# Will this change to a Trainium2 kernel pass its check?

The kernel runs 3 model parts in a row (bertl, olmo1, exaone) on the 8 cores of one Trainium2 chip. It is written with Tile and Bass and kept as a source tree under src/, which a build step joins into one file. The check builds it, runs it in the instruction-level simulator with the race detector on, and compares the outputs with a reference. The source before the change passes.

## The change

~~~diff
--- a/src/common/arena.py
+++ b/src/common/arena.py
@@ -127,6 +127,8 @@
     "gate3": (78336, [128, 4, 16], F32),
     "one_row": (67712, [1, 128], F32),
 }
+def share(k, a, b):
+    return k.span[a][0] < k.span[b][1] and k.span[b][0] < k.span[a][1]
 def place(k):
     nc = k.nc
     base = (nc.sbuf_base + 31) // 32 * 32
@@ -139,5 +141,6 @@
             for n in shape[1:]:
                 size *= n
             assert start + at + size <= end, name
+            k.span[name] = (start + at, start + at + size)
             k.t[name] = nc.alloc_sbuf_tensor_at(name, shape, dtype, offset=base + start + at)
 
--- a/src/common/kit.py
+++ b/src/common/kit.py
@@ -9,7 +9,7 @@
         self.tc, self.nc, self.ins, self.outs = tc, tc.nc, ins, outs
         self.pe, self.act, self.dve = tc.nc.tensor, tc.nc.scalar, tc.nc.vector
         self.pool, self.sp = tc.nc.gpsimd, tc.nc.sync
-        self.t, self.dram, self.named = {}, {}, {}
+        self.t, self.span, self.dram, self.named = {}, {}, {}, {}
     def sem(self, name):
         if name not in self.named:
             self.named[name] = self.tc.alloc_semaphore(name, fresh=name.startswith("r_"))
--- a/src/exaone/ffn.py
+++ b/src/exaone/ffn.py
@@ -1,5 +1,5 @@
 from src.common.banks import work
-from src.common.kit import ACT, ALU
+from src.common.kit import ACT, ALU, EXP_LN
 from src.common.stream import fetched, rows_view, slot
 from src.exaone import plan
 from src.order import base
@@ -20,6 +20,7 @@
     ps = k.bank[b][:, :128].rearrange("p (z i b) -> p z i b", z=2, i=4)
     k.act.wait_ge(k.ready[b], r + 1)
     k.act.activation(k.t["gate3"][:], ps[:, 0], ACT.Silu).then_inc(k.sem("e_gate"))
+    k.act.preload_act_table_set(EXP_LN)
     k.dve.wait_ge(k.sem("e_gate"), 1)
     k.dve.tensor_tensor(k.t["hid3"][:], k.t["gate3"][:], ps[:, 1], ALU.mult).then_inc(k.free[b])
 
--- a/src/exaone/project_out.py
+++ b/src/exaone/project_out.py
@@ -1,7 +1,7 @@
 from src.common.banks import emptied, filled, work
 from src.common.norms import rsqrt
 from src.common.exchange import ARRIVED, gather
-from src.common.kit import ACT, ALU, X, over_tiles, over_tokens
+from src.common.kit import ACT, ALU, EXP_LN, X, over_tiles, over_tokens
 from src.common.stream import fetched, rows_view, slot
 from src.exaone import plan
 from src.exaone.config import EPS, GA
@@ -57,6 +57,7 @@
     k.dve.tensor_tensor(t3[:], t3[:], over_tokens(k.t["e_vec"][:, gain : gain + 16], 16), ALU.mult).then_inc(k.sem("e_t3"))
     k.dve.wait_ge(k.sem("e_t3"), nth + 1)
 def sum_attention(k):
+    k.act.preload_act_table_set(EXP_LN)
     summed(k, "x31", k.t["o3e"], "r_e_o", 0)
 def sum_ffn(k):
     summed(k, "fin", k.t["d3e"], "r_e_d", 1)
--- a/src/exaone/query.py
+++ b/src/exaone/query.py
@@ -1,7 +1,7 @@
 from src.common.banks import emptied, filled, work
 from src.common.exchange import ARRIVED, gather
 from src.common.norms import rsqrt
-from src.common.kit import ACT, ALU, over_tiles
+from src.common.kit import ACT, ALU, EXP_LN, over_tiles
 from src.common.stream import fetched, rows_view, slot
 from src.exaone import plan
 from src.exaone.config import EPS
@@ -47,6 +47,7 @@
     k.pe.wait_ge(k.sem("e_sq"), 1)
     k.pe.wait_ge(k.free[b], r)
     k.pe.matmul(k.bank[b][:, :48], k.t["mean64"][:], k.t["qf_sq"][:], start=True, stop=True).then_inc(k.ready[b])
+    k.act.preload_act_table_set(EXP_LN)
     rsqrt(k, k.bank[b][:, :48], root[:, 0], root[:, 1], k.t["eps"][:, EPS : EPS + 1], (k.ready[b], r + 1), k.free[b], (k.free[b], r + 1), k.sem("e_root"))
     k.dve.wait_ge(k.sem("e_root"), 1)
     k.dve.tensor_tensor(qf, qf, root[:, 1], ALU.mult).then_inc(k.sem("e_qf"))
--- a/src/exaone/softmax.py
+++ b/src/exaone/softmax.py
@@ -1,5 +1,5 @@
 from src.common.banks import emptied, filled, half_words, hold, turn, work
-from src.common.kit import ACT, ALU, X
+from src.common.kit import ACT, ALU, EXP_LN, X
 from src.exaone.config import SCALE
 from src.order import base
 MAX, BIAS, SUM0, SUM1, NEW, TOTAL, INV = range(7)
@@ -25,6 +25,7 @@
     k.dve.wait_ge(k.sem("e_soft"), 1)
     k.dve.wait_ge(k.ready[new], rn + 1)
     k.dve.tensor_scalar(col(k, BIAS), col(k, MAX), k.bank[new][:64, :1], -SCALE, ALU.max, ALU.mult).then_inc(k.sem("e_soft"))
+    k.act.preload_act_table_set(EXP_LN)
     k.act.wait_ge(k.sem("e_soft"), 2)
     for z in range(2):
         b, r = hold(u + z)
--- a/src/order.py
+++ b/src/order.py
@@ -16,8 +16,8 @@
 D = [[("down", t, n) for n in range(4)] for t in range(4)]
 LAST = [(z, 0, i) for i in range(8) for z in ("gate", "up")] + D[0] + D[1] + [("red", 0), ("hand_over",), *G[0], ("rows", 0), *G[1]]
 LAST += [("project",), G[2][0], ("head_norm",), G[2][1], ("rotate",), G[3][0], ("score",), G[3][1], ("red", 1), G[4][0], ("weights",), G[4][1], ("mix3",)]
-LAST += [*G[5], ("rows", 1), ("mixed",), ("o3",), *G[6], *G[7], D[2][0], ("x31",), D[2][1], ("x31_norm",), D[2][2], ("gu3",), D[2][3], ("d3",), *D[3][:3]]
-LAST += [("red", 2), D[3][3], ("rows", 2), ("fin",), ("fin_norm",), ("red", 3), ("rows", 3), ("fin_rows",)]
+LAST += [*G[5], ("rows", 1), ("mixed",), ("o3",), *G[6], *G[7], D[2][0], ("x31",), D[2][1], ("x31_norm",), D[2][2], ("gu3",), D[2][3], ("d3",), *D[3]]
+LAST += [("red", 2), ("rows", 2), ("fin",), ("fin_norm",), ("red", 3), ("rows", 3), ("fin_rows",)]
 ORDER = MIDDLE + LAST
 USES = {"scores": (1, 0, 0), "weigh": (0, 0, 0), "turned": (0, 1, 0), "mix": (0, 0, 1), "op": (1, 0, 0), "sum": (1, 0, 0), "mean": (0, 0, 1), "scale": (0, 0, 1)}
 USES |= {"keys": (0, 1, 0), "gate": (1, 0, 0), "up": (0, 0, 0), "down": (1, 0, 0), "red": (1, 0, 0), "rows": (0, 2, 0), "hand_over": (0, 0, 0)}
--- a/src/schedule.py
+++ b/src/schedule.py
@@ -45,12 +45,7 @@
     banks.place(k)
     pid = k.sp.partition_id()
     k.dram["y0"] = nc.dram_tensor("y0_rows_dram", [768, 1024], BF)
-    rows = [k.t[f"rows{t}"] for t in range(4)]
-    done = {(k.sem("r_y0"), AT_RANK0): [k.dram["y0"][:, :]], (k.sem("y0_own"), 16): [k.dram["y0"][:, :]], (k.sem("y2_done"), 1): [k.t["y2_rows"][:]]}
-    for t in range(4):
-        done[k.sem(f"r_y1_{t}"), AT_RANK0] = [rows[t][:]]
-    rest = [t[:] for n, t in k.t.items() if n != "y2_rows"]
-    with tc.tile_critical(name="layers", done=done | {(k.sem("end"), 1): rest + [k.psum[:]]}):
+    with tc.tile_critical(name="layers", done=finished(k)):
         body(k, pid)
     for arm in tc.SwitchCoreId([mybir.EngineType.SP], n=128):
         if arm.logical % CORES == 0:
@@ -58,7 +53,14 @@
             for t in range(4):
                 if t == 3:
                     nc.sync.dma_start(out=outs[2][:, :], in_=k.t["y2_rows"][:])
-                nc.sync.dma_start(out=outs[1][t * 128 : t * 128 + 128, :], in_=rows[t][:])
+                nc.sync.dma_start(out=outs[1][t * 128 : t * 128 + 128, :], in_=k.t[f"rows{t}"][:])
+def finished(k):
+    ends = {f"rows{t}": (k.sem(f"r_y1_{t}"), AT_RANK0) for t in range(4)} | {"y2_rows": (k.sem("y2_done"), 1)}
+    done = {(k.sem("r_y0"), AT_RANK0): [k.dram["y0"][:, :]], (k.sem("y0_own"), 16): [k.dram["y0"][:, :]], (k.sem("end"), 1): [k.psum[:]]}
+    for name, tensor in k.t.items():
+        end = ends.get(name) or next((ends[n] for n in ends if arena.share(k, n, name)), (k.sem("end"), 1))
+        done.setdefault(end, []).append(tensor[:])
+    return done
 def body(k, pid):
     constants.fetch(k)
     constants.fetch_rows(k, k.act, k.t["b_raw"], [b_tensors(k)[n] for n in B_VECTORS], "b_vec_in")
@@ -77,8 +79,8 @@
     b_loads.fetch_block_rows(k, pid)
     stream.issue(k, loads, 0, 2)
     b_loads.fetch_own_rows(k, pid)
-    stream.issue(k, loads, 2, 10)
-    for arrival, first, last in (("r_b_mix", 10, 21), ("r_o_n", 21, 26), ("r_o_h1", 26, len(loads))):
+    stream.issue(k, loads, 2, 8)
+    for arrival, first, last in (("r_b_mix", 8, 21), ("r_o_n", 21, 26), ("r_o_h1", 26, len(loads))):
         k.sp.wait_ge(k.sem(arrival), ARRIVED)
         stream.issue(k, loads, first, last)
 def bertl(k):
~~~

## Review

The diff alters the completion map in src/schedule.py, the step order in src/order.py, the load split at 8 instead of 10, and table preloads. What does src/schedule.py set as order of work?

~~~text
$ cat -n src/schedule.py | sed -n '1,80p'
1	from concourse import mybir
2	from src.bertl import attention as b_attention
3	from src.bertl import ffn as b_ffn
4	from src.bertl import loads as b_loads
5	from src.bertl import norm_a as b_norm_a
6	from src.bertl import norm_m as b_norm_m
7	from src.bertl import oproj as b_oproj
8	from src.bertl import plan as b_plan
9	from src.bertl import qkv as b_qkv
10	from src.bertl import rows as b_rows
11	from src.bertl import turn_x as b_turn_x
12	from src.bertl.config import OWN, PEER, VEC_ROWS
13	from src.bertl.config import VECTORS as B_VECTORS
14	from src.bertl.config import tensors as b_tensors
15	from src.common import arena, banks, constants, stream
16	from src.common.exchange import ARRIVED, AT_RANK0, SENT, rows_sent
17	from src.common.kit import BF, CORES, Kit
18	from src.exaone import ffn as e_ffn
19	from src.exaone import final as e_final
20	from src.exaone import keys as e_keys
21	from src.exaone import loads as e_loads
22	from src.exaone import project_out as e_out
23	from src.exaone import query as e_query
24	from src.exaone import setup as e_setup
25	from src.exaone import softmax as e_softmax
26	from src.exaone import values as e_values
27	from src.olmo1 import attention as o_attention
28	from src.olmo1 import down as o_down
29	from src.olmo1 import fold as o_fold
30	from src.olmo1 import gate_up as o_gate_up
31	from src.olmo1 import handoff as o_handoff
32	from src.olmo1 import loads as o_loads
33	from src.olmo1 import norm_m as o_norm_m
34	from src.olmo1 import oproj as o_oproj
35	from src.olmo1 import plan as o_plan
36	from src.olmo1 import qkv as o_qkv
37	from src.olmo1 import reduce as o_reduce
38	from src.olmo1 import trig as o_trig
39	from src.olmo1.config import tensors as o_tensors
40	from src.order import ORDER
41	def run(tc, ins, outs):
42	    k = Kit(tc, ins, outs)
43	    nc = tc.nc
44	    arena.place(k)
45	    banks.place(k)
46	    pid = k.sp.partition_id()
47	    k.dram["y0"] = nc.dram_tensor("y0_rows_dram", [768, 1024], BF)
48	    rows = [k.t[f"rows{t}"] for t in range(4)]
49	    done = {(k.sem("r_y0"), AT_RANK0): [k.dram["y0"][:, :]], (k.sem("y0_own"), 16): [k.dram["y0"][:, :]], (k.sem("y2_done"), 1): [k.t["y2_rows"][:]]}
50	    for t in range(4):
51	        done[k.sem(f"r_y1_{t}"), AT_RANK0] = [rows[t][:]]
52	    rest = [t[:] for n, t in k.t.items() if n != "y2_rows"]
53	    with tc.tile_critical(name="layers", done=done | {(k.sem("end"), 1): rest + [k.psum[:]]}):
54	        body(k, pid)
55	    for arm in tc.SwitchCoreId([mybir.EngineType.SP], n=128):
56	        if arm.logical % CORES == 0:
57	            nc.sync.dma_start(out=outs[0][:, :], in_=k.dram["y0"][:, :])
58	            for t in range(4):
59	                if t == 3:
60	                    nc.sync.dma_start(out=outs[2][:, :], in_=k.t["y2_rows"][:])
61	                nc.sync.dma_start(out=outs[1][t * 128 : t * 128 + 128, :], in_=rows[t][:])
62	def body(k, pid):
63	    constants.fetch(k)
64	    constants.fetch_rows(k, k.act, k.t["b_raw"], [b_tensors(k)[n] for n in B_VECTORS], "b_vec_in")
65	    k.pool.wait_ge(k.sem("full1"), 32)
66	    constants.fetch_rows(k, k.pool, k.t["o_raw"], [o_tensors(k)[n] for n in ("g_a", "g_m")], "o_vec_in")
67	    o_loads.fetch_small(k)
68	    e_loads.fetch_small(k)
69	    loads = b_loads.weight_loads(k) + o_loads.weight_loads(k, e_loads.keys(k)) + e_loads.weight_loads(k)
70	    stream_loads(k, loads, pid)
71	    bertl(k)
72	    olmo1(k)
73	    for step in ORDER:
74	        STEPS[step[0]](k, *step[1:])
75	    end(k)
76	def stream_loads(k, loads, pid):
77	    b_loads.fetch_block_rows(k, pid)
78	    stream.issue(k, loads, 0, 2)
79	    b_loads.fetch_own_rows(k, pid)
80	    stream.issue(k, loads, 2, 10)
~~~

Lines 49 to 53 showed each rows tile listed both under r_y1_t and under end, and y2_rows under y2_done alone; what increments end was not shown. What do the rest of src/schedule.py's lines show for end, the steps and the load stream?

~~~text
$ cat -n src/schedule.py | sed -n '80,150p'
80	    stream.issue(k, loads, 2, 10)
81	    for arrival, first, last in (("r_b_mix", 10, 21), ("r_o_n", 21, 26), ("r_o_h1", 26, len(loads))):
82	        k.sp.wait_ge(k.sem(arrival), ARRIVED)
83	        stream.issue(k, loads, first, last)
84	def bertl(k):
85	    constants.make(k)
86	    b_turn_x.block_positions(k)
87	    b_qkv.project_qk(k)
88	    constants.to_columns(k, k.t["b_raw"], k.t["b_vec"], VEC_ROWS, "b_vec_in", 160, b_plan.T_VEC)
89	    b_qkv.project_v(k)
90	    b_qkv.copy_out(k)
91	    b_turn_x.own_positions(k)
92	    b_attention.run(k)
93	    b_oproj.exchange(k)
94	    constants.to_columns(k, k.t["o_raw"], k.t["o_vec"], 32, "o_vec_in", 32, o_plan.T_VEC)
95	    o_trig.run(k)
96	    e_setup.run(k)
97	    b_oproj.run(k)
98	    b_norm_a.run(k)
99	    o_fold.diagonals(k)
100	    for who in (OWN, PEER):
101	        b_ffn.up(k, who)
102	    for who in (PEER, OWN):
103	        b_ffn.down(k, who)
104	    for j in range(4, 8):
105	        e_keys.early(k, j)
106	    b_norm_m.run(k)
107	def olmo1(k):
108	    o_handoff.run(k)
109	    b_rows.run(k)
110	    o_fold.run(k)
111	    o_qkv.run(k)
112	    b_rows.send(k)
113	STEPS = {"scores": o_attention.scores, "weigh": o_attention.weigh, "turned": o_attention.turned, "mix": o_attention.mix, "op": o_oproj.run}
114	STEPS |= {"sum": o_oproj.add_up, "mean": o_norm_m.mean, "scale": o_norm_m.scale, "keys": e_keys.run}
115	STEPS |= {"gate": o_gate_up.gate, "up": o_gate_up.up, "down": o_down.run, "red": o_reduce.run, "rows": o_reduce.rows}
116	STEPS |= {"hand_over": e_query.hand_over, "project": e_query.project, "head_norm": e_query.head_norm, "rotate": e_query.rotate}
117	STEPS |= {"score": e_softmax.score, "weights": e_softmax.weights, "mix3": e_values.mix, "mixed": e_values.mixed}
118	STEPS |= {"o3": e_out.attention_part, "x31": e_out.sum_attention, "x31_norm": e_out.after_attention, "gu3": e_ffn.run}
119	STEPS |= {"d3": e_out.ffn_part, "fin": e_out.sum_ffn, "fin_norm": e_final.run, "fin_rows": e_final.rows}
120	def end(k):
121	    k.pool.wait_ge(k.sem("sent"), SENT + 16 * 3)
122	    k.pool.wait_ge(k.sem("credits_out"), 32)
123	    for t in range(4):
124	        k.pool.wait_ge(k.sem(f"o_mid_sent{t}"), 16)
125	        k.pool.wait_ge(k.sem(f"o_sent{t}"), 16)
126	    k.pool.wait_ge(k.sem("pair_sent"), 32)
127	    rows_sent(k, 5)
128	    k.pool.sem_inc(k.sem("end"), 1)
~~~

Lines 49 to 53 of src/schedule.py left open where the tiles lie. Which slots and bytes does the first part of src/common/arena.py give?

~~~text
$ cat -n src/common/arena.py | sed -n '1,75p'
1	from src.common.kit import BF, F32
2	SLOTS, SLOT = 15, 8192
3	CONST, RING = 0, 11264
4	WORK = RING + SLOTS * SLOT
5	END = WORK + 78592
6	SIZE = {BF: 2, F32: 4}
7	CONSTANTS = {
8	    "tab": (0, [128, 612], BF),
9	    "ones_f": (1248, [128, 128], F32),
10	    "ones_h": (1760, [128, 2, 128], BF),
11	    "eps": (2272, [128, 2], F32),
12	    "b_vec": (2304, [128, 70], F32),
13	    "b_raw": (2656, [70, 128], BF),
14	    "scaled_bq": (2912, [128, 2], F32),
15	    "y0": (3072, [128, 8, 96], BF),
16	    "y0_rows": (4608, [96, 1024], BF),
17	    "trig": (6656, [128, 2, 512], BF),
18	    "o_vec": (8704, [128, 32], F32),
19	    "e_vec": (8832, [128, 32], F32),
20	    "e_gain": (8960, [128, 2], F32),
21	    "turn": (8992, [128, 3, 128], F32),
22	    "mean64": (10528, [128, 128], F32),
23	    "hid3": (11040, [128, 4, 16], BF),
24	    "one_col": (11168, [128, 1], F32),
25	}
26	BERTL = {
27	    "tab_f": (0, [128, 612], F32),
28	    "xb": (2560, [128, 3, 1024], BF),
29	    "xo": (8704, [96, 1024], BF),
30	    "xt": (10752, [128, 8, 384], BF),
31	    "xot": (16896, [128, 8, 96], BF),
32	    "q": (18432, [128, 2, 384], BF),
33	    "k": (19968, [128, 2, 384], BF),
34	    "v": (21504, [128, 3, 256], BF),
35	    "p": (23040, [128, 4, 384], BF),
36	    "pt0": (26112, [128, 2, 3, 384], BF),
37	    "pt1": (53248, [128, 2, 3, 384], BF),
38	    "stat": (30720, [128, 3, 12], F32),
39	    "mix": (30880, [128, 8, 2, 3, 16], BF),
40	    "mixr": (32416, [128, 8, 96], BF),
41	    "x1": (33952, [128, 8, 96], F32),
42	    "sq": (37024, [128, 8, 96], BF),
43	    "rstd": (38560, [128, 2, 96], F32),
44	    "h1": (39328, [128, 8, 96], BF),
45	    "x1n": (40864, [128, 8, 96], F32),
46	    "hid": (43936, [128, 2, 16, 96], BF),
47	    "h1_peer": (10752, [128, 8, 96], BF),
48	    "y_peer": (12288, [128, 8, 96], BF),
49	    "y_part": (68608, [128, 8, 96], BF),
50	    "y": (50080, [128, 8, 96], F32),
51	}
52	OLMO1 = {
53	    "nt": (0, [128, 8, 8, 64], BF),
54	    "nord": (8192, [128, 8, 512], BF),
55	    "ab": (16384, [128, 2, 2, 512], BF),
56	    "diag_g": (18432, [128, 16, 128], BF),
57	    "q2": (20480, [128, 2, 512], BF),
58	    "k2": (22528, [128, 2, 512], BF),
59	    "v2": (24576, [128, 4, 256], BF),
60	    "p2": (26624, [128, 4, 512], BF),
61	    "pt2": (30720, [128, 2, 1280], BF),
62	    "n0": (53248, [128, 8, 64], F32),
63	    "n0_sq": (55296, [128, 8, 64], BF),
64	    "nb": (56320, [128, 8, 64], BF),
65	    "root2": (50176, [128, 2, 64], F32),
66	    "o_raw": (57856, [32, 128], BF),
67	    "trig_raw": (58112, [128, 2, 4, 2, 64], BF),
68	    "fsum": (60416, [128, 2, 96], F32),
69	    "stat2": (50688, [128, 3, 8], F32),
70	    "part_o0": (16384, [128, 2048], BF),
71	    "part_o1": (8192, [128, 2048], BF),
72	    "recv_o0": (39936, [128, 2048], BF),
73	    "recv_o1": (44032, [128, 2048], BF),
74	    "recv_o2": (61440, [128, 2048], BF),
75	    "recv_o3": (65536, [128, 2048], BF),
~~~

The diff moves the last down step ahead of red 2, and src/schedule.py lines 113 to 119 map the steps. What do the orders and bank uses of src/order.py say in full?

~~~text
$ cat -n src/order.py | sed -n '1,60p'
1	from src.olmo1 import plan
2	def attention():
3	    ops = [("op", t, n) for t in range(2) for n in range(4)]
4	    out = []
5	    for i in range(13):
6	        out += [("scores", i)] * (i < 8) + [("weigh", i - 1)] * (1 <= i < 9) + [("turned", i - 3)] * (3 <= i < 11)
7	        if i == 8:
8	            out += [("mix", 0, 0), ("mix", 0, 1)]
9	        out += ops[2 * (i - 9) : 2 * (i - 8)] if i > 8 else []
10	    return out + [("mix", 1, 0), ("mix", 1, 1)]
11	def ops(t):
12	    return [("op", t, n) for n in range(4)]
13	MIDDLE = attention() + ops(2) + ops(3) + [("sum", 0), ("sum", 1), ("mean", 0), ("scale", 0)]
14	MIDDLE += [("sum", 2), ("sum", 3), ("mean", 1), ("keys", 0), ("keys", 1), ("scale", 1), ("keys", 2), ("keys", 3)]
15	G = [[(z, 1, i) for z in ("gate", "up")] for i in range(8)]
16	D = [[("down", t, n) for n in range(4)] for t in range(4)]
17	LAST = [(z, 0, i) for i in range(8) for z in ("gate", "up")] + D[0] + D[1] + [("red", 0), ("hand_over",), *G[0], ("rows", 0), *G[1]]
18	LAST += [("project",), G[2][0], ("head_norm",), G[2][1], ("rotate",), G[3][0], ("score",), G[3][1], ("red", 1), G[4][0], ("weights",), G[4][1], ("mix3",)]
19	LAST += [*G[5], ("rows", 1), ("mixed",), ("o3",), *G[6], *G[7], D[2][0], ("x31",), D[2][1], ("x31_norm",), D[2][2], ("gu3",), D[2][3], ("d3",), *D[3][:3]]
20	LAST += [("red", 2), D[3][3], ("rows", 2), ("fin",), ("fin_norm",), ("red", 3), ("rows", 3), ("fin_rows",)]
21	ORDER = MIDDLE + LAST
22	USES = {"scores": (1, 0, 0), "weigh": (0, 0, 0), "turned": (0, 1, 0), "mix": (0, 0, 1), "op": (1, 0, 0), "sum": (1, 0, 0), "mean": (0, 0, 1), "scale": (0, 0, 1)}
23	USES |= {"keys": (0, 1, 0), "gate": (1, 0, 0), "up": (0, 0, 0), "down": (1, 0, 0), "red": (1, 0, 0), "rows": (0, 2, 0), "hand_over": (0, 0, 0)}
24	USES |= {"project": (2, 0, 0), "head_norm": (1, 0, 0), "rotate": (1, 0, 0), "score": (1, 0, 2), "weights": (0, 1, 0), "mix3": (1, 0, 2), "mixed": (1, 0, 0)}
25	USES |= {"o3": (1, 0, 0), "x31": (1, 0, 0), "x31_norm": (1, 0, 0), "gu3": (1, 0, 0), "d3": (1, 0, 0), "fin": (1, 0, 0), "fin_norm": (1, 0, 0), "fin_rows": (0, 2, 0)}
26	BASE = {}
27	_at = (plan.W_END, plan.T_END, plan.L_END)
28	for _step in ORDER:
29	    BASE[_step] = _at
30	    _at = tuple(x + y for x, y in zip(_at, USES[_step[0]]))
31	def base(*step, ring=0):
32	    return BASE[step][ring]
~~~

src/schedule.py lines 28 and 115 lead to src/olmo1/down.py. What does the down step wait for, on which engines?

~~~text
$ cat -n src/olmo1/down.py | sed -n '1,40p'
1	from src.common.banks import emptied, work
2	from src.common.exchange import CREDIT, SENT, scatter
3	from src.common.stream import fetched, rows_view, slot
4	from src.olmo1 import plan
5	from src.order import base
6	def run(k, t, n):
7	    b, r = work(base("down", t, n))
8	    k.pe.wait_ge(k.free[b], r)
9	    for kk in range(8):
10	        if n == 0 and t % 2 == 0:
11	            k.pe.wait_ge(*emptied(k, work, base("gate", t // 2, kk)))
12	        if n == 0 and kk % 2 == 0:
13	            fetched(k, k.pe, plan.N_DOWN + kk // 2)
14	        w = rows_view(slot(k, plan.N_DOWN + kk // 2), 2, 2048)
15	        mm = k.pe.matmul(k.bank[b], k.t["hid2"][:, kk, t % 2 * 128 : t % 2 * 128 + 128], w[:, kk % 2, n * 512 : n * 512 + 512], start=kk == 0, stop=kk == 7)
16	    mm.then_inc(k.ready[b])
17	    engine = (k.act, k.dve)[n % 2]
18	    engine.wait_ge(k.ready[b], r + 1)
19	    if t >= 1 and n < 2:
20	        engine.wait_ge(k.sem(f"o_sent{t - 1}"), 16)
21	    dst = k.t["part"][:, n * 512 : n * 512 + 512]
22	    copy = k.act.copy(dst, k.bank[b]) if n % 2 == 0 else k.dve.tensor_copy(dst, k.bank[b])
23	    copy.then_inc(k.free[b])
24	    if n == 3:
25	        send(k, t)
26	def send(k, t):
27	    for n in range(4):
28	        k.pool.wait_ge(*emptied(k, work, base("down", t, n)))
29	    if t == 0:
30	        k.pool.wait_ge(k.sem("sent"), SENT)
31	    if t >= 2:
32	        k.pool.wait_ge(k.sem(f"r_o_credit{t - 2}"), CREDIT)
33	    scatter(k, k.t["recv"][:, t % 2, :], k.t["part"][:], f"r_o_part{t}", "R (S c) f -> S (R c) f", sent=f"o_sent{t}")
~~~

The order change in src/order.py lines 19 and 20 puts down 3 3 before red 2. What do red and rows in src/olmo1/reduce.py wait for, write and put on pool?

~~~text
$ cat -n src/olmo1/reduce.py | sed -n '1,50p'
1	from src.common.banks import emptied, filled, half_words, turn, work
2	from src.common.exchange import ARRIVED, give_credit, to_rank0
3	from src.common.kit import ALU
4	from src.order import base
5	def run(k, t):
6	    b, r = work(base("red", t))
7	    k.pe.wait_ge(k.sem(f"r_o_part{t}"), ARRIVED)
8	    k.pe.wait_ge(k.free[b], r)
9	    for m in range(16):
10	        mm = k.pe.matmul(k.bank[b][:, m * 16 : m * 16 + 16], k.t["recv"][:, t % 2, m * 128 : m * 128 + 128], k.tab["sum16"], start=True, stop=True)
11	    mm.then_inc(k.ready[b])
12	    k.dve.wait_ge(k.ready[b], r + 1)
13	    ps = k.bank[b][:, :256].rearrange("p (m c) -> p m c", m=16)
14	    k.dve.tensor_tensor(k.t["y1t"][:, t], ps, k.t["x2"][:, :, t * 16 : t * 16 + 16], ALU.add).then_inc(k.free[b])
15	    if t < 2:
16	        k.pool.wait_ge(*filled(k, work, base("red", t)))
17	        give_credit(k, f"r_o_credit{t}")
18	def rows(k, t):
19	    k.pe.wait_ge(*emptied(k, work, base("red", t)))
20	    dst = k.t[f"rows{t}"][:16, :]
21	    for z in range(2):
22	        u = base("rows", t, ring=1) + z
23	        b, r = turn(u)
24	        k.pe.wait_ge(k.free[b], r)
25	        for m in range(8):
26	            last = k.pe.transpose(half_words(k, b)[:16, m * 128 : m * 128 + 128], k.t["y1t"][:, t, 8 * z + m, :], k.tab["ident"])
27	        last.then_inc(k.ready[b])
28	        engine = (k.act, k.dve)[z]
29	        engine.wait_ge(*filled(k, turn, u))
30	        out, src = dst[:, z * 1024 : z * 1024 + 1024], half_words(k, b)[:16, :]
31	        copy = k.act.copy(out, src) if z == 0 else k.dve.tensor_copy(out, src)
32	        copy.then_inc(k.free[b])
33	        k.pool.wait_ge(*emptied(k, turn, u))
34	    to_rank0(k, lambda rank: k.t[f"rows{t}"][16 * rank : 16 * rank + 16, :], dst, f"r_y1_{t}")
~~~

The to_rank0 and scatter helpers live in src/common/exchange.py. Which semaphores do they increment, and what are AT_RANK0, SENT and ARRIVED?

~~~text
$ cat -n src/common/exchange.py | sed -n '1,70p'
1	from concourse.replica_groups import get_cc_xor_peer_info
2	from src.common.kit import CORES, GROUPS
3	ARRIVED = 16
4	CREDIT = 16
5	SENT = 16 * 4
6	def route(logical):
7	    rank = logical % CORES
8	    return get_cc_xor_peer_info(logical, rank) if rank else None
9	AT_RANK0 = sum(route(r).peer_dma_mask.bit_count() for r in range(1, CORES))
10	def to_rank0(k, place, src, arrival):
11	    for arm in k.pool.switch_core_id(n=128):
12	        peer = route(arm.logical)
13	        if peer:
14	            k.pool.remote_dma(place(arm.logical % CORES), src, remote_sem=k.sem(arrival), local_sem=k.sem("rows_sent"), pid=peer.peer_pid,
15	                              routing_id=peer.peer_routing_id, dma_engine_mask=peer.peer_dma_mask)
16	            k.pool.sem_inc(k.sem(arrival), AT_RANK0)
17	PAIR = 16
18	def to_peer(k, out, src, arrival):
19	    for arm in k.pool.switch_core_id(n=128):
20	        peer = get_cc_xor_peer_info(arm.logical, 1)
21	        assert peer.peer_dma_mask.bit_count() == PAIR
22	        k.pool.remote_dma(out, src, remote_sem=k.sem(arrival), local_sem=k.sem("pair_sent"), pid=peer.peer_pid, routing_id=peer.peer_routing_id,
23	                          dma_engine_mask=peer.peer_dma_mask)
24	def rows_sent(k, sends):
25	    for arm in k.pool.switch_core_id(n=128):
26	        peer = route(arm.logical)
27	        if peer:
28	            k.pool.wait_ge(k.sem("rows_sent"), sends * peer.peer_dma_mask.bit_count())
29	def scatter(k, out, src, arrival, pattern, first=False, sent="sent"):
30	    return k.pool.remote_dma_broadcast_einops(out, src, remote_sem=k.sem(arrival), local_sem=k.sem(sent), rearrange=pattern,
31	                                              bir_kernel_barrier=GROUPS if first else None)
32	def gather(k, out, src, arrival, pattern, sent="sent"):
33	    return k.pool.remote_dma_broadcast_einops(out, src, remote_sem=k.sem(arrival), local_sem=k.sem(sent), repeat=pattern)
34	def give_credit(k, credit):
35	    return k.pool.remote_sem_update_broadcast(k.sem(credit), k.sem("credits_out"), replica_group_size=8)
~~~

reduce.py lines 31 to 34 and exchange.py lines 12 to 16 show that rank 0 copies its own rows itself, and that a core's own increment of r_y1_t stands only in the arms with a peer, so not on rank 0. Line 49 of src/schedule.py lists y2_rows under y2_done. What orders the writers of y2_rows before that increment in src/exaone/final.py?

~~~text
$ cat -n src/exaone/final.py | sed -n '1,35p'
1	from src.common.banks import emptied, half_words, turn
2	from src.common.kit import ALU
3	from src.exaone.config import GM
4	from src.exaone.project_out import normed
5	from src.order import base
6	def run(k):
7	    normed(k, "fin", GM, 1)
8	    k.dve.wait_ge(k.sem("e_x31"), 2)
9	    k.dve.tensor_tensor(k.t["y2"][:], k.t["t3"][:], k.t["x31"][:], ALU.add).then_inc(k.sem("e_y2"))
10	def rows(k):
11	    k.pe.wait_ge(k.sem("e_y2"), 1)
12	    for z in range(2):
13	        u = base("fin_rows", ring=1) + z
14	        b, r = turn(u)
15	        k.pe.wait_ge(k.free[b], r)
16	        for m in range(8):
17	            last = k.pe.transpose(half_words(k, b)[:16, m * 128 : m * 128 + 128], k.t["y2"][:, 8 * z + m, :], k.tab["ident"])
18	        last.then_inc(k.ready[b])
19	        engine = (k.act, k.dve)[z]
20	        engine.wait_ge(k.ready[b], r + 1)
21	        out, src = k.t["y2_rows"][:, z * 1024 : z * 1024 + 1024], half_words(k, b)[:16, :]
22	        copy = k.act.copy(out, src) if z == 0 else k.dve.tensor_copy(out, src)
23	        copy.then_inc(k.free[b])
24	    for z in range(2):
25	        k.pool.wait_ge(*emptied(k, turn, base("fin_rows", ring=1) + z))
26	    k.pool.sem_inc(k.sem("y2_done"), 1)
~~~

The split at 8 holds loads 8 and 9 behind r_b_mix. Which lines of src/bertl/loads.py build the list of weights, and with which releases?

~~~text
$ grep -rnE . src/bertl/loads.py
1:from concourse import bass
2:from src.bertl import plan
3:from src.bertl.config import tensors
4:from src.common.banks import filled, hold, work
5:from src.common.stream import Load, block, rows_view, slot
6:def weight_loads(k):
7:    w = tensors(k)
8:    qk = slot(k, plan.N_QK)
9:    halves = (qk[:, :2048], qk[:, 2048:])
10:    out = [Load([(rows_view(v, 8, 256), w[n].rearrange("(p m) n -> p m n", p=128)) for v, n in zip(halves, ("w_q", "w_k"))],
11:                filled(k, work, plan.W_QKV + 3))]
12:    v, src = rows_view(slot(k, plan.N_V), 8, 256), w["w_v"].rearrange("(p m) n -> p m n", p=128)
13:    out.append(Load([(v[:64], src[:64]), (v[64:], src[64:])], filled(k, work, plan.W_QKV + 6)))
14:    for i in range(2):
15:        out.append(block(k, plan.N_O + i, w["w_o"][i * 512 : i * 512 + 512, :], 4, 1024, filled(k, work, plan.W_OUT + 7)))
16:    for q in range(4):
17:        out.append(block(k, plan.N_UP + q, w["w_up"][:, q * 512 : q * 512 + 512], 8, 512, filled(k, work, plan.W_UP + 8 + 2 * q + 1)))
18:    for q in range(4):
19:        out.append(block(k, plan.N_DOWN + q, w["w_down"][q * 512 : q * 512 + 512, :], 4, 1024, filled(k, hold, plan.L_DOWN + 1)))
20:    return out
21:def fetch_block_rows(k, pid):
22:    x = tensors(k)["x"]
23:    for t in range(3):
24:        k.sp.dma_start(out=k.t["xb"][:, t, :], in_=x[bass.ds((pid // 4) * 384 + t * 128, 128), :]).then_inc(k.sem(f"b_x_in{t}"), 16)
25:def fetch_own_rows(k, pid):
26:    x = tensors(k)["x"]
27:    for t in range(6):
28:        k.sp.dma_start(out=k.t["xo"][t * 16 : t * 16 + 16, :], in_=x[bass.ds(pid * 16 + t * 128, 16), :]).then_inc(k.sem("b_own_in"), 16)
~~~

The last releases on SP decide whether its later reads of rows0 to rows2 follow the copies of rank 0. Which loads and releases does src/exaone/loads.py list?

~~~text
$ grep -rnE . src/exaone/loads.py
1:from src.bertl import plan as early
2:from src.common.banks import filled, turn
3:from src.common.constants import fetch_rows
4:from src.common.stream import Load, block, slot
5:from src.common.tables import KEPT
6:from src.exaone import plan
7:from src.exaone.config import tensors
8:from src.olmo1 import plan as before
9:from src.order import base
10:def cache(k, n, past, release):
11:    out = []
12:    for z in range(2):
13:        v = slot(k, n + z).rearrange("p (b a d) -> p b a d", b=8, a=8)
14:        src = past[z * 8 : z * 8 + 8, 0].rearrange("b (p a) d -> p b a d", a=8)
15:        out.append(Load([(v[:, :4], src[:, :4]), (v[:, 4:], src[:, 4:])], release[z]))
16:    return out
17:def keys(k):
18:    return cache(k, before.N_KEYS, tensors(k)["k_past"], [filled(k, turn, base("keys", 3, ring=1)), filled(k, turn, early.T_KEYS + 3)])
19:def weight_loads(k):
20:    w = tensors(k)
21:    out = [block(k, plan.N_Q, w["w_q"], 16, 256, None)]
22:    kv = slot(k, plan.N_KV)[:, :2048].rearrange("p (z m n) -> p z m n", z=2, m=16)
23:    out.append(Load([(kv[:, z], w[n].rearrange("(m p) n -> p m n", p=128)) for z, n in enumerate(("w_k", "w_v"))], None))
24:    out += cache(k, plan.N_V, w["v_past"], (None, None))
25:    out.append(block(k, plan.N_O, w["w_o"], 2, 2048, None))
26:    for q in range(2):
27:        for z, n in enumerate(("w_gate", "w_up")):
28:            out.append(block(k, plan.N_GU + 2 * q + z, w[n][:, q * 256 : q * 256 + 256], 16, 256, None))
29:    for i in range(2):
30:        out.append(block(k, plan.N_DOWN + i, w["w_down"][i * 256 : i * 256 + 256, :], 2, 2048, None))
31:    return out
32:def fetch_small(k):
33:    w, small = tensors(k), k.sem("e_small_in")
34:    table = k.nc.inline_tensor(KEPT)
35:    k.pool.dma_start(out=k.t["mean64"][:], in_=table[:, :128]).then_inc(small, 16)
36:    k.pool.dma_start(out=k.t["dup"][:], in_=table[:, 128:].rearrange("p (a w c) -> p a w c", a=2, w=3)).then_inc(small, 16)
37:    for z, n in enumerate(("cos", "sin")):
38:        k.pool.dma_start(out=k.t["cs_raw"][0:1, z, :], in_=w[n][0:1, :]).then_inc(small, 16)
39:    for z, n in enumerate(("g_qn", "g_kn")):
40:        for a in range(2):
(43 lines in all)
~~~

The list of loads joins three layers in src/schedule.py line 69. Which loads and releases does src/olmo1/loads.py list?

~~~text
$ grep -rnE . src/olmo1/loads.py
1:from src.common.banks import filled, turn, work
2:from src.common.stream import block
3:from src.olmo1 import plan
4:from src.olmo1.config import tensors
5:from src.order import base
6:def weight_loads(k, keys):
7:    w = tensors(k)
8:    used = [filled(k, work, plan.W_QKV + plan.QKV_ORDER.index(n)) for n in ("q1", "k1", "v3")]
9:    out = [block(k, plan.N_QKV + z, w[n], 16, 256, used[z]) for z, n in enumerate(("w_q", "w_k", "w_v"))]
10:    out += keys
11:    out.append(block(k, plan.N_O, w["w_o"], 2, 2048, filled(k, work, base("op", 3, 3))))
12:    for q in range(4):
13:        for z, n in enumerate(("w_gate", "w_up")):
14:            out.append(block(k, plan.N_GU + 2 * q + z, w[n][:, q * 256 : q * 256 + 256], 16, 256, filled(k, work, base("gate", 1, 2 * q + 1))))
15:    for i in range(4):
16:        out.append(block(k, plan.N_DOWN + i, w["w_down"][i * 256 : i * 256 + 256, :], 2, 2048, filled(k, work, base("down", 3, 3))))
17:    return out
18:def fetch_small(k):
19:    w = tensors(k)
20:    for z, n in enumerate(("cos", "sin")):
21:        for a in range(2):
22:            k.pool.dma_start(out=k.t["trig_raw"][:, z, :, a, :], in_=w[n].rearrange("(t p) d -> p t d", p=128)).then_inc(k.sem("o_trig_in"), 16)
~~~

The last lines put loads 8 to 11 at the down weights of bertl and the last of 41 loads behind gate 1 7. Lines 12 to 16 of src/common/exchange.py left rank 0 without its own increment of r_y1_t. Which lines of the whole of src/ put a wait on sp, the queue of the later reads, or start work there?

~~~text
$ grep -rnE 'k\.sp\b|nc\.sync|\.sp\.' src
src/bertl/loads.py:24:        k.sp.dma_start(out=k.t["xb"][:, t, :], in_=x[bass.ds((pid // 4) * 384 + t * 128, 128), :]).then_inc(k.sem(f"b_x_in{t}"), 16)
src/bertl/loads.py:28:        k.sp.dma_start(out=k.t["xo"][t * 16 : t * 16 + 16, :], in_=x[bass.ds(pid * 16 + t * 128, 16), :]).then_inc(k.sem("b_own_in"), 16)
src/schedule.py:46:    pid = k.sp.partition_id()
src/schedule.py:57:            nc.sync.dma_start(out=outs[0][:, :], in_=k.dram["y0"][:, :])
src/schedule.py:60:                    nc.sync.dma_start(out=outs[2][:, :], in_=k.t["y2_rows"][:])
src/schedule.py:61:                nc.sync.dma_start(out=outs[1][t * 128 : t * 128 + 128, :], in_=rows[t][:])
src/schedule.py:82:        k.sp.wait_ge(k.sem(arrival), ARRIVED)
src/common/kit.py:11:        self.pool, self.sp = tc.nc.gpsimd, tc.nc.sync
src/common/stream.py:18:            k.sp.wait_ge(*loads[n - SLOTS].release)
src/common/stream.py:20:            k.sp.dma_start(out=view, in_=src).then_inc(k.sem(f"full{n % SLOTS}"), 16)
~~~

The grep over src/ shows that SP's own waits are those of src/schedule.py line 82 and src/common/stream.py line 18. Rows2 on rank 0 weighs most. Does the changed kernel report that missing order?

## Verdict

1. The change lists each rows tile under r_y1_t alone and aliases under the same keys; it also moves down 3 3 and splits loads at 8.
2. Before, rows tiles stood under r_y1_t and, through rest (schedule.py 51 to 53), under end. Pool raises end after its waits on the local copies (reduce.py 33, schedule.py 128).
3. Now SP reads rows2 after r_y1_2. exchange.py 12 to 16 increments it on a core only in an arm with a peer, so on rank 0 only remote landings raise it. Rank 0's own 16 rows are copied by act and dve (reduce.py 30 to 32), and nothing there raises r_y1_2. Remote senders depend on rank 0's part 2, sent before its red 2.
4. SP's other waits (schedule.py 82, stream.py 18) end with gate 1 7, ahead of rows 2 in order.py. rows3 is read after y2_done, likely covered; y2_rows is guarded by final.py 24 to 26.
5. Down 3 3 needs credit 1, given in red 1, so no cycle was found. Loads 8 to 11 are the bertl down weights, behind r_b_mix: likely harmless.
6. Weightiest: rows2 on rank 0 is read with no order after its own copies, a data race.

Forecast: data race.

## The check

~~~text
tile_stack_bertl_olmo1_exaone.py: 47 modules, 1801 lines
E   concourse.bass_interp.WorkerRaceCondition: Worker process crashed during simulation: 1 (exit code 1)
E   Worker 1 raised bass_rust.RaceCondition: Single-core race (core 0)
E   READ(timed_kernel/rows1_170) without proper synchronization with prior op WRITE(timed_kernel/rows1_170) which is Activation instruction #181, but this READ is only synchronized with Activation instructions through #180. The current op is SDMA packets on HWDGE queue of SP (qSPDynamicHW) engines 0,1,2,3,4,5,6,7,8,9,10,11,12,13,14,15 (#93 on engine 0).
E   Prior Instruction I-4774 : ACT TensorCopy wait:S[ready4]>=22 out=[dt.bfloat16@timed_kernel/rows1_170_set:[[2048, 16], [1, 1024]]] in=[dt.bfloat16@psum_set+4096:[[8192, 16], [1, 1024]]]  update:S[free4]++1 layer=timed_kernel
E   Current Instruction I-6744 :  SP DMACopy wait:S[r_y1_1]>=80 out=[dt.bfloat16@out_1_set+262144:[[2048, 128], [1, 2048]]] in=[dt.bfloat16@timed_kernel/rows1_170_set:[[2048, 128], [1, 2048]]] queue=qSPDynamicHW mode=Copy oob_is_err=True cce_op=AluOpType.bypass single_packet=False ant_dge_precooked=True  update:S[DMAHW2_88]+=16 layer=timed_kernel
E   Prior WRITE AP: PhysicalAccessPattern(ap=[[2048, 16], [1, 1024]], offset=0, dtype=dt.bfloat16, dynamic_ap_info=None, memref='timed_kernel/rows1_170', memsetref='timed_kernel/rows1_170_set', shape_register=None, bass_ap=None)
E   Current READ AP: PhysicalAccessPattern(ap=[[2048, 128], [1, 2048]], offset=0, dtype=dt.bfloat16, dynamic_ap_info=None, memref='timed_kernel/rows1_170', memsetref='timed_kernel/rows1_170_set', shape_register=None, bass_ap=None)
E   Shadow view of prior WRITE:2030
E   Shadow view of current READ:2063
E   Prior Instruction Traceback:
E     File "test_sim_stack_bertl_olmo1_exaone.py", line 1161, in test_tile_stack_bertl_olmo1_exaone
E       _rtest()
E     File "test_sim_stack_bertl_olmo1_exaone.py", line 867, in test_tile_stack_bertl_olmo1_exaone
E       _ret = tile_stack_bertl_olmo1_exaone_kernel(tc, ins, outs)
E     File "src/main.py:6, in tile_stack_bertl_olmo1_exaone_kernel
E       schedule__run(tc, ins, outs)
E     File "src/schedule.py:49, in schedule__run
E       schedule__body(k, pid)
E     File "src/schedule.py:76, in schedule__body
E       schedule__STEPS[step[0]](k, *step[1:])
E     File "src/olmo1/reduce.py:31, in olmo1_reduce__rows
E       copy = k.act.copy(out, src) if z == 0 else k.dve.tensor_copy(out, src)
E   Current Instruction Traceback:
E     File "test_sim_stack_bertl_olmo1_exaone.py", line 1161, in test_tile_stack_bertl_olmo1_exaone
E       _rtest()
E     File "test_sim_stack_bertl_olmo1_exaone.py", line 867, in test_tile_stack_bertl_olmo1_exaone
E       _ret = tile_stack_bertl_olmo1_exaone_kernel(tc, ins, outs)
E     File "src/main.py:6, in tile_stack_bertl_olmo1_exaone_kernel
E       schedule__run(tc, ins, outs)
E     File "src/schedule.py:56, in schedule__run
E       nc.sync.dma_start(out=outs[1][t * 128 : t * 128 + 128, :], in_=k.t[f"rows{t}"][:])
E   caused by RuntimeError: in instruction I-6744: OpDebugInfo(OpDebugInfoData { op_name: None, tensorizer_id: None, filename: Some("tile_stack_bertl_olmo1_exaone.py"), lineno: Some(1720), bass_funcname: Some("schedule__run"), kernel_name: Some("test_tile_stack_bertl_olmo1_exaone:timed_kernel"), 
1 failed
~~~

## Finding the cause

The run raised a data race: SP's read of rows1 waits r_y1_1 at 80 and misses the act copy of reduce.py line 31. A count raised by pool after reduce.py line 33 could order it. Which sem_inc calls and rows semaphores exist in src/ now?

~~~text
$ grep -rnE 'sem_inc|rows_sent|rows_own' src
src/schedule.py:16:from src.common.exchange import ARRIVED, AT_RANK0, SENT, rows_sent
src/schedule.py:129:    rows_sent(k, 5)
src/schedule.py:130:    k.pool.sem_inc(k.sem("end"), 1)
src/common/exchange.py:14:            k.pool.remote_dma(place(arm.logical % CORES), src, remote_sem=k.sem(arrival), local_sem=k.sem("rows_sent"), pid=peer.peer_pid,
src/common/exchange.py:16:            k.pool.sem_inc(k.sem(arrival), AT_RANK0)
src/common/exchange.py:24:def rows_sent(k, sends):
src/common/exchange.py:28:            k.pool.wait_ge(k.sem("rows_sent"), sends * peer.peer_dma_mask.bit_count())
src/exaone/final.py:26:    k.pool.sem_inc(k.sem("y2_done"), 1)
~~~

What are the exact lines of the function finished in the changed src/schedule.py, and which keys do the aliases of rows0 to rows3 get?

~~~text
$ cat -n src/schedule.py | sed -n '41,66p'
41	def run(tc, ins, outs):
42	    k = Kit(tc, ins, outs)
43	    nc = tc.nc
44	    arena.place(k)
45	    banks.place(k)
46	    pid = k.sp.partition_id()
47	    k.dram["y0"] = nc.dram_tensor("y0_rows_dram", [768, 1024], BF)
48	    with tc.tile_critical(name="layers", done=finished(k)):
49	        body(k, pid)
50	    for arm in tc.SwitchCoreId([mybir.EngineType.SP], n=128):
51	        if arm.logical % CORES == 0:
52	            nc.sync.dma_start(out=outs[0][:, :], in_=k.dram["y0"][:, :])
53	            for t in range(4):
54	                if t == 3:
55	                    nc.sync.dma_start(out=outs[2][:, :], in_=k.t["y2_rows"][:])
56	                nc.sync.dma_start(out=outs[1][t * 128 : t * 128 + 128, :], in_=k.t[f"rows{t}"][:])
57	def finished(k):
58	    ends = {f"rows{t}": (k.sem(f"r_y1_{t}"), AT_RANK0) for t in range(4)} | {"y2_rows": (k.sem("y2_done"), 1)}
59	    done = {(k.sem("r_y0"), AT_RANK0): [k.dram["y0"][:, :]], (k.sem("y0_own"), 16): [k.dram["y0"][:, :]], (k.sem("end"), 1): [k.psum[:]]}
60	    for name, tensor in k.t.items():
61	        end = ends.get(name) or next((ends[n] for n in ends if arena.share(k, n, name)), (k.sem("end"), 1))
62	        done.setdefault(end, []).append(tensor[:])
63	    return done
64	def body(k, pid):
65	    constants.fetch(k)
66	    constants.fetch_rows(k, k.act, k.t["b_raw"], [b_tensors(k)[n] for n in B_VECTORS], "b_vec_in")
~~~

The semaphore for a local count would come from Kit.sem. How does src/common/kit.py create semaphores by name, and what does the prefix r_ change?

~~~text
$ cat -n src/common/kit.py | sed -n '1,30p'
1	from concourse import bass, mybir
2	BF, F32 = mybir.dt.bfloat16, mybir.dt.float32
3	ACT, ALU, X = mybir.ActivationFunctionType, mybir.AluOpType, mybir.AxisListType.X
4	GROUPS = [list(range(8))]
5	CORES = 8
6	EXP_LN = "natural_log_exp_and_others"
7	class Kit:
8	    def __init__(self, tc, ins, outs):
9	        self.tc, self.nc, self.ins, self.outs = tc, tc.nc, ins, outs
10	        self.pe, self.act, self.dve = tc.nc.tensor, tc.nc.scalar, tc.nc.vector
11	        self.pool, self.sp = tc.nc.gpsimd, tc.nc.sync
12	        self.t, self.span, self.dram, self.named = {}, {}, {}, {}
13	    def sem(self, name):
14	        if name not in self.named:
15	            self.named[name] = self.tc.alloc_semaphore(name, fresh=name.startswith("r_"))
16	        return self.named[name]
17	def over_tiles(ap, n):
18	    p, f = ap.shape
19	    return ap.unsqueeze(1).to_broadcast([p, n, f])
20	def over_tokens(ap, n):
21	    p, m = ap.shape
22	    return ap.unsqueeze(2).to_broadcast([p, m, n])
~~~

Lines 57 to 63 of src/schedule.py give rows0 to rows3 and their aliases the keys r_y1_t alone, and no semaphore of the name rows_own stands in src/. kit.py lines 13 to 16 create one on first use. Does the kernel pass with a local count raised by pool and listed as a second key?

The message names a race on core 0: SP's DMA of rows1 at src/schedule.py line 56 waits r_y1_1 at 80, but not for the act copy into rows1[:16] at src/olmo1/reduce.py line 31. In exchange.py lines 12 to 16 only arms with a peer raise r_y1_t on their own core, so on rank 0 the value comes from remote landings, which do not depend on rank 0's copies. SP's own waits had covered the act clock only through 180; the copy is 181. Before the change, rest listed the rows tiles under end as well, which pool raises after its waits on those copies in reduce.py line 33. In finished, lines 58 and 61 leave r_y1_t alone, dropping that guard.

~~~diff
--- a/src/olmo1/reduce.py
+++ b/src/olmo1/reduce.py
@@ -31,5 +31,6 @@
         copy = k.act.copy(out, src) if z == 0 else k.dve.tensor_copy(out, src)
         copy.then_inc(k.free[b])
         k.pool.wait_ge(*emptied(k, turn, u))
+    k.pool.sem_inc(k.sem("rows_own"), 1)
     to_rank0(k, lambda rank: k.t[f"rows{t}"][16 * rank : 16 * rank + 16, :], dst, f"r_y1_{t}")
 
--- a/src/schedule.py
+++ b/src/schedule.py
@@ -55,11 +55,12 @@
                     nc.sync.dma_start(out=outs[2][:, :], in_=k.t["y2_rows"][:])
                 nc.sync.dma_start(out=outs[1][t * 128 : t * 128 + 128, :], in_=k.t[f"rows{t}"][:])
 def finished(k):
-    ends = {f"rows{t}": (k.sem(f"r_y1_{t}"), AT_RANK0) for t in range(4)} | {"y2_rows": (k.sem("y2_done"), 1)}
+    ends = {f"rows{t}": [(k.sem(f"r_y1_{t}"), AT_RANK0), (k.sem("rows_own"), t + 1)] for t in range(4)} | {"y2_rows": [(k.sem("y2_done"), 1)]}
     done = {(k.sem("r_y0"), AT_RANK0): [k.dram["y0"][:, :]], (k.sem("y0_own"), 16): [k.dram["y0"][:, :]], (k.sem("end"), 1): [k.psum[:]]}
     for name, tensor in k.t.items():
-        end = ends.get(name) or next((ends[n] for n in ends if arena.share(k, n, name)), (k.sem("end"), 1))
-        done.setdefault(end, []).append(tensor[:])
+        found = ends.get(name) or next((ends[n] for n in ends if arena.share(k, n, name)), [(k.sem("end"), 1)])
+        for end in found:
+            done.setdefault(end, []).append(tensor[:])
     return done
 def body(k, pid):
     constants.fetch(k)
~~~

The kernel likely passes: SP's read of each rows tile then waits for r_y1_t and for rows_own at t + 1, which pool raises after both local copies, while the reads still need not wait for end. A further race on an alias of y2_rows or a refusal of the added semaphore is the remaining risk.

~~~text
tile_stack_bertl_olmo1_exaone.py: 47 modules, 1803 lines
Relative error of output 0 in the simulator: 3.034e-03
Relative error of output 1 in the simulator: 5.762e-03
Relative error of output 2 in the simulator: 8.779e-03
1 passed
~~~

The fix was run again with one part left out at a time (lines of the changed kernel):
- src/olmo1/reduce.py:34: needed; without it: E   concourse.bass_interp.DeadlockException: Deadlock detected!
- src/schedule.py:58: needed; without it: E   AssertionError: done= takes {(semaphore, value): [tiles]}: TypeError: 'SemaphoreHandle' object is not an instance of 'tuple'
- src/schedule.py:61: needed; without it: E   TypeError: unhashable type: 'list'

## Why

In the changed src/schedule.py, `finished` lists rows0 to rows3 under r_y1_t alone; the old `rest` also put them under end. On rank 0 only remote landings raise r_y1_t, since line 16 of src/common/exchange.py stands in the branch for cores with a peer, while act and dve copy rank 0's own 16 rows (src/olmo1/reduce.py line 31). The run reported RaceCondition on core 0: SP's read of rows1, waiting for r_y1_1 at 80, against the act copy. It stopped there, so it shows nothing on rows2, which the verdict weighed most. With rows_own as second key and the rest of the change kept, the check passed. To carry away: rank 0's read of rows1 raced with the count of arrivals alone, and held with a second count that pool raised after the local copies: end before, rows_own afterwards.

Read before the verdict: src/schedule.py:1-80, src/schedule.py:80-150, src/common/arena.py:1-75, src/order.py:1-60, src/olmo1/down.py:1-40, src/olmo1/reduce.py:1-50, src/common/exchange.py:1-70, src/exaone/final.py:1-35.
